# Will this change to a Trainium2 kernel pass its check?

The kernel runs 3 model parts in a row (loftr, wavlm, wan) on the 8 cores of one Trainium2 chip. It is written with Tile and Bass and kept as a source tree under src/, which a build step joins into one file. The check builds it, runs it in the instruction-level simulator with the race detector on, and compares the outputs with a reference. The source before the change passes.

## The change

~~~diff
--- a/src/common/matmul.py
+++ b/src/common/matmul.py
@@ -13,7 +13,7 @@
                 wait(t, k)
             ins = nc.tensor.matmul(
                 bank[:, t * n : (t + 1) * n],
-                lhsT=w[:, k, (first + t) * 128 : (first + t + 1) * 128],
+                lhsT=(w(k) if callable(w) else w[:, k, :])[:, (first + t) * 128 : (first + t + 1) * 128],
                 rhs=x(k) if callable(x) else x[:, k, :],
                 start=False,
                 stop=last and k == ks[-1],
--- a/src/common/norms.py
+++ b/src/common/norms.py
@@ -26,11 +26,21 @@
     h.act.then(h.nc.scalar.activation(out, x, ACT.Ln, bias=eps, scale=scale))
     return h.act.up(h.nc.scalar.activation(out, out, ACT.Exp, bias=factor, scale=-0.5))
 def gain_and_bias(h, *, x, out, gain, bias, kt, chunks=()):
-    h.dve.wait(h.dve, h.dve.n)
+    nc, act, dve = h.nc, h.act, h.dve
+    have = dve.n
+    act.wait(dve, have)
+    dve.wait(dve, have)
     for k in range(kt):
         dst = chunks[k // 3][:, k % 3, :] if chunks else out[:, k, :]
-        ins = h.nc.vector.tensor_scalar(dst, x[:, k, :], gain[:, k : k + 1], bias[:, k : k + 1], ALU.mult, ALU.add)
+        g, b = gain[:, k : k + 1], bias[:, k : k + 1]
+        if k % 3 == 2:
+            act.up(nc.scalar.activation(dst, x[:, k, :], ACT.Identity, bias=b, scale=g))
+        else:
+            ins = nc.vector.tensor_scalar(dst, x[:, k, :], g, b, ALU.mult, ALU.add)
+        if k % 3 == 1:
+            dve.up(ins)
         if chunks and k % 3 == 2:
-            h.dve.holds(chunks[k // 3], at=h.dve.up(ins))
-    return h.dve.n if chunks else h.dve.up(ins)
+            dve.holds(chunks[k // 3], at=dve.n)
+            act.holds(chunks[k // 3], at=act.n)
+    return [(dve, dve.n), (act, act.n)]
 
--- /dev/null
+++ b/src/common/warm.py
@@ -0,0 +1,6 @@
+def warm(h, k, bank, count):
+    rhs = k["ident"][:, :].unsqueeze(1).to_broadcast([128, 4, 128])
+    for _ in range(count):
+        ins = h.nc.tensor.matmul(bank[:, :], lhsT=k["ident"][:, :], rhs=rhs, start=True, stop=True)
+    return h.pe.up(ins)
+
--- a/src/loftr/attend.py
+++ b/src/loftr/attend.py
@@ -2,8 +2,9 @@
 from src.loftr.config import HEADS, KT, N, NA, PAIRS
 ALU, ACT = mybir.AluOpType, mybir.ActivationFunctionType
 BF16 = mybir.dt.bfloat16
-def inside(h, k, t):
+def inside(h, k, t, q):
     nc, pe, dve = h.nc, h.pe, h.dve
+    pe.wait(dve, q)
     mask = k["causal"][:, :].unsqueeze(1).to_broadcast([N, 6, N])
     for part in range(2):
         bank = h.bank[4 + part]
--- a/src/loftr/close.py
+++ b/src/loftr/close.py
@@ -21,7 +21,8 @@
     return norms.gain_and_bias(h, x=t["l_n"], out=t["l_h"], gain=k["vecs"][:, G_M : G_M + KT], bias=k["vecs"][:, B_M : B_M + KT], kt=KT)
 def feed_forward(h, k, t, have):
     nc, pe, act, dve = h.nc, h.pe, h.act, h.dve
-    pe.wait(dve, have)
+    for lane, count in have:
+        pe.wait(lane, count)
     hid = []
     for part in range(2):
         bank = h.bank[6 + part]
--- a/src/loftr/front.py
+++ b/src/loftr/front.py
@@ -61,33 +61,34 @@
         x = e[rows, :].rearrange("p (k n) -> p k n", **shape)
         ins = nc.vector.scalar_tensor_tensor(out, z, 1.0, x, ALU.add, ALU.max)
     return dve.up(ins)
-def project(h, s, k, t, have):
+def _weights(h, s, name):
+    def wait(tile, kk):
+        if tile == 0 and kk in (0, KT // 2):
+            h.pe.wait(*s.at["l", name, kk // (KT // 2)])
+    return wait
+def keys_values(h, s, k, t, have):
     nc, pe, act, dve = h.nc, h.pe, h.act, h.dve
     hT = t["l_h"]
-    pe.wait(dve, have)
+    for lane, count in have:
+        pe.wait(lane, count)
     pe.wait(s.small, s.small.n)
-    def weights(name):
-        def wait(tile, kk):
-            if tile == 0 and kk in (0, KT // 2):
-                pe.wait(*s.at["l", name, kk // (KT // 2)])
-        return wait
     matmul.bias_cols(nc, h.bank[3][:, 0:480], t["l_bias"][0:6, 1, :], k["pick80"], 6, N)
-    keys = pe.up(matmul.weight_cols(nc, h.bank[3], t["l_wk"], hT, range(KT), 6, N, wait=weights("k")))
-    ins = matmul.token_rows(nc, h.bank[4:6], hT, t["l_wv"], t["l_bv"], k["ones"], KT, N, 384, wait=weights("v"))
-    vals = pe.up(ins)
-    matmul.bias_cols(nc, h.bank[6][:, 0:480], t["l_bias"][0:6, 0, :], k["pick80"], 6, N)
-    qs = pe.up(matmul.weight_cols(nc, h.bank[6], t["l_wq"], hT, range(KT), 6, N, wait=weights("q")))
+    keys = pe.up(matmul.weight_cols(nc, h.bank[3], t["l_wk"], hT, range(KT), 6, N, wait=_weights(h, s, "k")))
+    vals = pe.up(matmul.token_rows(nc, h.bank[4:6], hT, t["l_wv"], t["l_bv"], k["ones"], KT, N, 384, wait=_weights(h, s, "v")))
     kT = feature_map(h, h.bank[3], keys, t["l_e1"], [(slice(0, 128), t["l_kT"][:, :, :])])
     act.wait(pe, vals)
     for part in range(2):
         src = h.bank[4 + part][0:N, 0:384].rearrange("p (a b) -> p a b", b=64)
         ins = nc.scalar.copy(t["l_v1"][:, part * 6 : part * 6 + 6, 0:64], src)
-    v1 = act.up(ins)
-    qbd = feature_map(
+    return kT, act.up(ins)
+def queries(h, k, t):
+    nc, pe = h.nc, h.pe
+    matmul.bias_cols(nc, h.bank[6][:, 0:480], t["l_bias"][0:6, 0, :], k["pick80"], 6, N)
+    qs = pe.up(matmul.weight_cols(nc, h.bank[6], t["l_wq"], t["l_h"], range(KT), 6, N))
+    return feature_map(
         h, h.bank[6], qs, t["l_e2"],
         [(slice(0, 64), t["l_qbd"][0:64, :, 0, :]), (slice(64, 128), t["l_qbd"][64:128, :, 1, :])],
     )
-    return kT, v1, qbd
 def states(h, k, t, kT, v1):
     nc, pe, act, dve = h.nc, h.pe, h.act, h.dve
     pe.wait(dve, kT)
--- a/src/loftr/layer.py
+++ b/src/loftr/layer.py
@@ -1,4 +1,5 @@
 from src.common import consts, vectors
+from src.common.warm import warm
 from src.common.lanes import GELU, LN_EXP
 from src.loftr import attend, close, front
 def _names(t, *names):
@@ -24,24 +25,28 @@
         h.pe.wait(h.pool, picks)
         h.act.wait(h.pool, zeroed)
         h.dve.wait(h.pool, zeroed)
-        kT, v1, qbd = front.project(h, s, k, t, have)
+        kT, v1 = front.keys_values(h, s, k, t, have)
         front.states(h, k, t, kT, v1)
-        h.pe.holds(*_names(t, "xrow", "kT", "knat", "v1", "h", "wk", "wv", "wq", "bias", "bv", "vrows"), *h.bank)
+        used = [*h.bank[0:6], h.bank[7]]
+        h.pe.holds(*_names(t, "xrow", "kT", "knat", "v1", "h", "wk", "wv", "bias", "bv", "vrows"), *used)
         h.pe.holds(*(k[n] for n in ("ident", "ones", "pick80")))
-        h.dve.holds(*_names(t, "xT", "c", "sq", "rs", "n", "h", "kT", "e1", "e2", "qbd", "v1", "send"), *h.bank)
+        h.dve.holds(*_names(t, "xT", "c", "sq", "rs", "n", "h", "kT", "e1", "v1", "send"), *used)
         h.dve.holds(*(k[n] for n in ("ident", "ones", "vecs")))
-        h.act.holds(*_names(t, "c", "sq", "e1", "e2", "v1", "knat", "send"), *h.bank)
-        h.pool.holds(*(k[n] for n in ("flip", "swap", "causal", "pick80", "pick64", "earlier", "every", "percore", "cols", "table", "eye")))
+        h.act.holds(*_names(t, "c", "sq", "e1", "v1", "knat", "send", "n", "h"), k["vecs"], *used)
+        h.pool.holds(t["l_qbd"], *(k[n] for n in ("flip", "swap", "causal", "pick80", "pick64", "earlier", "every", "percore", "cols", "table", "eye")))
 def inside(h, k, t):
     with h.section("loftr_inside"):
-        attend.inside(h, k, t)
-        vectors.turn(h, k["vecs"], t["l_vrows"], 12, 24, k["ident"], h.bank[6])
-        h.pe.holds(*_names(t, "kT", "qbd", "vrows"), k["ident"], *h.bank[4:7])
-        h.dve.holds(t["l_sm"], k["causal"], k["vecs"], *h.bank[4:7])
+        attend.inside(h, k, t, front.queries(h, k, t))
+        vectors.turn(h, k["vecs"], t["l_vrows"], 12, 24, k["ident"], h.bank[7])
+        warm(h, k, h.bank[3], 4)
+        h.pe.holds(*_names(t, "kT", "qbd", "vrows", "wq", "h", "bias"), k["ident"], k["pick80"], *h.bank[3:8])
+        h.act.holds(t["l_e2"])
+        h.dve.holds(*_names(t, "sm", "e2", "qbd"), k["causal"], k["vecs"], *h.bank[4:8])
 def prefix(h, k, t):
     with h.section("loftr_prefix"):
         attend.before(h, k, t)
-        h.pe.holds(t["l_got"], k["earlier"], k["every"], *h.bank[0:2])
+        warm(h, k, h.bank[7], 10)
+        h.pe.holds(t["l_got"], k["earlier"], k["every"], k["ident"], *h.bank[0:2], h.bank[7])
         h.act.holds(t["l_pre"], h.bank[0])
         h.dve.holds(t["l_pre"], h.bank[1])
 def closing(h, k, t):
@@ -54,7 +59,7 @@
         h.pe.holds(*_names(t, "sm", "v1", "qbd", "pab", "mix", "mixT", "x1b", "sq", "h", "hid", "wo", "wup", "wdown", "bias"), *h.bank)
         h.pe.holds(*(k[n] for n in ("ident", "ones", "pick80")))
         h.dve.holds(*_names(t, "rs", "mix", "x1", "xT", "c", "sq", "n", "h", "y"), k["vecs"], *h.bank)
-        h.act.holds(*_names(t, "mixT", "x1", "x1b", "c", "sq", "hid"), *h.bank)
+        h.act.holds(*_names(t, "mixT", "x1", "x1b", "c", "sq", "hid", "n", "h"), k["vecs"], *h.bank)
 def rows_out(h, k, t):
     with h.section("loftr_rows"):
         close.token_major(h, k, t)
--- a/src/schedule.py
+++ b/src/schedule.py
@@ -35,12 +35,14 @@
     wavlm.zeros(h, k, w)
     exchange.scatter(tc, (l["l_got"][:, :], l["l_send"][:, :]), pattern=exchange.ROWS)
     loftr.inside(h, k, l)
+    with h.section("small_wavlm", [s.late]):
+        wavlm_loads.small_loads(h, s.late, nc.scalar, k, w, ins)
     loftr.prefix(h, k, l)
     exchange.scatter(tc, (l["l_pab"][:, :], l["l_pre"][:, :]), pattern=exchange.ROWS)
-    with s.block(h, "stream_wavlm", gate=l["l_pab"], small=s.late):
+    with h.section("small_wan", [s.late]):
+        wan_loads.vector_rows(h, s.late, nc.scalar, k["rows2"], ins)
+    with s.block(h, "stream_wavlm", gate=l["l_pab"]):
         loftr_front.later_loads(s, l, ins, ("mdown",))
-        wavlm_loads.small_loads(h, s.late, nc.sync, k, w, ins)
-        wan_loads.vector_rows(h, s.late, nc.sync, k["rows2"], ins)
         wavlm_loads.loads(s, w, ins)
         wan_loads.slot_columns(h, s, n, ins)
     loftr.closing(h, k, l)
@@ -49,47 +51,50 @@
     wavlm.project(h, s, k, w, l["l_y"], l["l_y"][:, :, 0:NA])
     exchange.gather(tc, (flat(w["w_kg"]), flat3(w["w_ks"])), (w["w_vg"][:, :, :], w["w_vs"][:, :]))
     loftr.rows_out(h, k, l)
+    wan.keep_warm(h, k, 14)
+    wavlm.attention(h, s, k, w, l["l_y"], l["l_y"][:, :, 0:NA])
     with s.block(h, "stream_mod", gate=w["w_vg"], small=s.late):
+        wan_loads.mem_rows(s, n, ins)
         wavlm_loads.ffn_loads(s, w, ins)
         wan_loads.mod_columns(s, n, ins, 0)
         wan_loads.mod_columns(s, n, ins, 1)
         wan_loads.late_small(h, s.late, nc.sync, n, ins)
-    wavlm.attention(h, s, k, w, l["l_y"], l["l_y"][:, :, 0:NA])
     exchange.gather(tc, *((flat(w[f"w_xg{c}"]), flat3(w[f"w_nb{c}"])) for c in range(2)))
+    wan.mem_columns(h, k, n)
     wan.modulation(h, k, n)
     exchange.gather(tc, (n["n_modg"][:, :].rearrange("p (r c) -> p r c", r=8), n["n_msend"][:, :]))
     exchange.quiet_gather(tc, y0_all[:, :, :], l["l_ynat"][:, :], "R p f -> S R p f", w["w_xg1"][:, :, :, :])
     with s.block(h, "stream_cross", gate=w["w_xg1"]):
         wan_loads.cross_columns(s, n, ins)
+        wan_loads.square(s, n, ins, "cq", range(0, 1))
     wavlm.feed_forward(h, k, w)
     exchange.scatter(tc, *((flat(w[f"w_parts{c}"]), flat(w[f"w_part{c}"])) for c in range(2)))
     wan.spread(h, k, n)
-    wan.fold(h, n, range(0, 4))
-    wan.mem_columns(h, k, n)
+    wan.fold(h, n, range(0, 6))
+    wan.cross_project(h, k, n)
     with s.block(h, "stream_o", gate=w["w_parts1"]):
-        wan_loads.square(s, n, ins, "cq", range(0, 3))
+        wan_loads.square(s, n, ins, "cq", range(1, 4))
     wavlm.finish(h, k, w)
+    exchange.quiet_gather(
+        tc, n["n_kv2g"][:, :, :, :, :].rearrange("p t a r c -> p (t a) r c"), flat(n["n_kvs2"], "p t a c -> p (t a) c"),
+        "R p j c -> S p j R c", w["w_parts1"][:, :, :, :])
     wan.input_norm(h, k, n, w)
     exchange.gather(tc, (flat(n["n_ng"]), flat3(n["n_wn"])))
-    wan.fold(h, n, range(4, 6))
-    wan.cross_project(h, k, n)
-    with s.block(h, "stream_cq", gate=n["n_ng"], small=s.late):
-        wan_loads.rope_rows(h, s.late, nc.sync, n, ins)
-        wan_loads.square(s, n, ins, "cq", range(3, 4))
-        wan_loads.square(s, n, ins, "o", range(0, 2))
+    with s.block(h, "stream_cq", gate=n["n_ng"]):
+        wan_loads.square(s, n, ins, "o", range(0, 3))
+    wan.rope_tables(h, k, n)
+    wan.keep_warm(h, k, 8)
     wan.queries_keys(h, k, n)
     exchange.gather(tc, (n["n_sg"][:, :], n["n_srow"][:, :]), pattern="R p f -> S (R p) f")
-    exchange.quiet_gather(
-        tc, n["n_kv2g"][:, :, :, :, :].rearrange("p t a r c -> p (t a) r c"), flat(n["n_kvs2"], "p t a c -> p (t a) c"),
-        "R p j c -> S p j R c", n["n_sg"][:, :])
-    wan.rope_tables(h, k, n)
     wan.values_rope(h, k, n)
+    wan.keep_warm(h, k, 6, bank=5)
     with s.block(h, "stream_co", gate=n["n_sg"]):
-        wan_loads.square(s, n, ins, "o", range(2, 4))
+        wan_loads.square(s, n, ins, "o", range(3, 4))
         wan_loads.square(s, n, ins, "co", range(0, 2))
     wan.self_attention(h, k, n)
     exchange.scatter(tc, (flat(n["n_recv"]), flat(n["n_send"])))
     wan.cross_keys(h, k, n)
+    wan.keep_warm(h, k, 8)
     wan.zeros(h, n)
     wavlm.rows_out(h, k, w)
     with s.block(h, "stream_last", gate=n["n_recv"]):
@@ -99,6 +104,7 @@
         wan_loads.feed_forward(s, n, ins)
     exchange.gather(tc, *((flat(n[f"n_hg{c}"]), flat3(n[f"n_h3{c}"])) for c in range(4)))
     exchange.quiet_gather(tc, y1_all[:, :, :], w["w_ynat"][:, :], "R p f -> S R p f", n["n_hg3"][:, :, :, :])
+    wan.keep_warm(h, k, 10)
     wan.feed_forward(h, k, n)
     exchange.scatter(tc, *((flat(n[f"n_parts{c}"]), flat(n[f"n_part{c}"])) for c in range(4)))
     y0 = outs[0]
--- a/src/wan/layer.py
+++ b/src/wan/layer.py
@@ -1,5 +1,6 @@
 from src.common import ffn
 from src.common.lanes import GELU, LN_EXP
+from src.common.warm import warm
 from src.wan import close, crosskv, mod, qkv, rope, selfatt, tokens
 from src.wan.config import B_UP, KA, KB, KT, QA, QB, UP_ROWS, UP_TILES
 def _names(t, *ns):
@@ -15,6 +16,10 @@
         mod.columns(h, k, t, h.bank[7])
         h.pe.holds(*_names(t, "wmod", "sc"), h.bank[7])
         h.dve.holds(t["n_msend"], k["vecs2"], h.bank[7])
+def keep_warm(h, k, count, bank=7):
+    with h.section("warm"):
+        warm(h, k, h.bank[bank], count)
+        h.pe.holds(k["ident"], h.bank[bank])
 def mem_columns(h, k, t):
     with h.section("wan_mem"):
         crosskv.turn_mem(h, k, t, h.bank[0:3])
@@ -41,6 +46,7 @@
 def fold(h, t, rows):
     with h.section("wan_fold"):
         mod.fold(h, t, rows)
+        h.act.holds(*_names(t, "raw", "mods", "junk32"))
         h.dve.holds(*_names(t, "raw", "mods", "wf", "junk32"))
 def rope_tables(h, k, t):
     with h.section("wan_tables"):
@@ -62,12 +68,16 @@
         h.dve.holds(*_names(t, "kq", "bslot"), k["vecs2"], *h.bank[0:6])
 def values_rope(h, k, t):
     with h.section("wan_rope"):
+        done = []
+        for i, slot in enumerate((KA, KB, QA, QB)):
+            done.append(rope.rotate(
+                h, k, t, at=qkv.AT[slot], n=qkv.WIDTH[slot], bank=h.bank[i], buffer=i % 2, free=done[i - 2] if i > 1 else 0,
+                table=512 if slot == QB else 0))
         qkv.values(h, t)
-        for i, slot in enumerate((KA, KB, QA, QB)):
-            rope.rotate(h, k, t, at=qkv.AT[slot], n=qkv.WIDTH[slot], bank=h.bank[i], have=0, table=512 if slot == QB else 0)
         h.pe.holds(*_names(t, "ng", "wf", "kq"), k["swap"], *h.bank[0:4], *h.bank[6:8])
         h.act.holds(t["n_v"], *h.bank[6:8])
-        h.dve.holds(*_names(t, "v", "kq", "cs", "t1", "t2", "rot"), *h.bank[0:4], *h.bank[6:8])
+        h.pool.holds(*_names(t, "kq", "cs", "t1"))
+        h.dve.holds(*_names(t, "v", "cs", "t1", "t2", "rot"), *h.bank[0:4], *h.bank[6:8])
 def self_attention(h, k, t):
     with h.section("wan_selfatt"):
         keys, rq = selfatt.scales(h, k, t)
@@ -87,9 +97,9 @@
         x3b = tokens.cross_output(h, k, t, cmix)
         tokens.second_norm(h, k, t, x3b)
         h.table(GELU)
-        h.pe.holds(*_names(t, "mixB", "bias", "x2b", "sq", "q2p", "k2T", "p2", "pT2", "kv2g", "cmix", "wco", "x3b"))
+        h.pe.holds(*_names(t, "mixB", "bias", "x2b", "sq", "q2p", "k2T", "p2", "pT2", "kv2g", "cmix", "wco0", "wco1", "wco2", "wco3", "x3b"))
         h.pe.holds(k["pick64"], k["ones"], k["ident"], *h.bank)
-        h.act.holds(*_names(t, "x2", "x2b", "sq", "rs", "p2", "neg", "tot", "pT2", "cmix", "x3", "x3b", "c"), *h.bank)
+        h.act.holds(*_names(t, "x2", "x2b", "sq", "rs", "p2", "neg", "tot", "pT2", "cmix", "x3", "x3b", "c", "n", "mods"), *h.bank)
         h.dve.holds(*_names(t, "mixB", "x2", "mods", "q2p", "rs", "neg", "tot", "p2", "pT2", "cmix", "x3", "c", "n"), w["w_y"], *h.bank)
 def feed_forward(h, k, t):
     with h.section("wan_ffn"):
--- a/src/wan/loads.py
+++ b/src/wan/loads.py
@@ -4,6 +4,7 @@
 def slots(me):
     return (me // 2) * 3 + (me % 2) * 2, (me // 2) * 3 + 1
 def vector_rows(h, lane, engine, rows, ins):
+    lane.holds(rows)
     def up(dst, src):
         lane.up(engine.dma_start(out=dst, in_=src), 16)
     def lines(name):
@@ -20,8 +21,9 @@
     up(rows[G_CQ : G_CQ + 12, :], lines("g_cqn"))
     up(rows[G_CK : G_CK + 12, :], lines("g_ckn"))
     up(rows[B_UP : B_UP + 5, 0:112], ins["wan_b_up"].rearrange("(n p) -> n p", p=112))
+def mem_rows(s, t, ins):
+    s.halves(("n", "mem"), t["n_mem"], ins["wan_mem"], parts=1)
 def cross_columns(s, t, ins):
-    s.halves(("n", "mem"), t["n_mem"], ins["wan_mem"], parts=1)
     for i, name in enumerate(("w_ck", "w_cv")):
         s.load(t["n_wckv"][:, :, i * 192 : i * 192 + 192], weight_view(ins["wan_" + name]), t["n_wckv"])
 def mod_columns(s, t, ins, part):
@@ -35,9 +37,8 @@
         s.load(t["n_raw"][:, :, i, :], weight_view(ins["wan_" + name])[:, :, bass.ds(first * 128, 256)], t["n_raw"])
 def square(s, t, ins, name, parts):
     src = weight_view(ins["wan_w_" + name])
-    for i in parts:
-        rows = slice(3 * i, 3 * i + 3)
-        s.load(t["n_w" + name][:, rows, :], src[:, rows, :], t["n_w" + name])
+    for q in parts:
+        s.load(t[f"n_w{name}{q}"][:, :, :], src[:, 3 * q : 3 * q + 3, :], t[f"n_w{name}{q}"])
 def feed_forward(s, t, ins):
     s.load(t["n_wup"][:, :, :], weight_view(ins["wan_w_up"]), t["n_wup"])
     s.load(t["n_wdown"][:, :, :], ins["wan_w_down"].rearrange("(k p) n -> p k n", p=112), t["n_wdown"])
@@ -46,12 +47,10 @@
         lane.up(engine.dma_start(out=t["n_bias"][:, i, :], in_=ins["wan_" + name].rearrange("(n p) -> n p", p=128)), 16)
     for i, name in enumerate(("b_ck", "b_cv")):
         lane.up(engine.dma_start(out=t["n_bckv"][0:1, i * 192 : i * 192 + 192], in_=ins["wan_" + name].unsqueeze(0)), 16)
-    lane.holds(t["n_bias"], t["n_bckv"])
-def rope_rows(h, lane, engine, t, ins):
     half = h.me(engine) % 2
     for i, name in enumerate(("cos", "sin")):
         src = ins["wan_" + name].rearrange("(a p) d -> p a d", p=128)
         lane.up(engine.dma_start(out=t["n_csn"][:, i * 6 : i * 6 + 4, :], in_=src), 16)
         lane.up(engine.dma_start(out=t["n_csn"][:, i * 6 + 4 : i * 6 + 6, :], in_=src[:, bass.ds(half * 2, 2), :]), 16)
-    lane.holds(t["n_csn"])
+    lane.holds(t["n_bias"], t["n_bckv"], t["n_csn"])
 
--- a/src/wan/mod.py
+++ b/src/wan/mod.py
@@ -49,15 +49,20 @@
     dve.then(ins)
     return dve.up(nc.vector.tensor_tensor(t["n_bslot"][:, 0:6], t["n_bslot"][:, 0:6], k["vecs2"][:, B_SLOT : B_SLOT + 6], ALU.add))
 def fold(h, t, rows):
-    nc, dve = h.nc, h.dve
-    half = h.me(nc.vector) % 2
+    nc, act, dve = h.nc, h.act, h.dve
     wf = t["n_wf"][:, :, :, :].rearrange("p k (a e) c -> p k a e c", e=2)
+    halves = [h.me(e) % 2 for e in (nc.scalar, nc.vector)]
+    done = []
     for kk in rows:
         for slot in range(2):
-            at = half * 128 if slot == 0 else (1 - half) * 128
-            top, low = (t["n_raw"][:, i, :, bass.ds(at, 128)] for i in (kk, 6 + kk))
+            at = [x * 128 if slot == 0 else (1 - x) * 128 for x in halves]
+            low = t["n_raw"][:, 6 + kk, :, bass.ds(at[0], 128)]
+            top = t["n_raw"][:, kk, :, bass.ds(at[1], 128)]
             tmp = t["n_junk32"][:, slot, :, :]
-            dve.then(nc.vector.tensor_scalar(tmp, low, t["n_mods"][:, SCALE1 + 6 + kk : SCALE1 + 7 + kk], None, ALU.mult))
-            dve.then(nc.vector.scalar_tensor_tensor(
-                wf[:, kk, :, slot, :], top, t["n_mods"][:, SCALE1 + kk : SCALE1 + kk + 1], tmp, ALU.mult, ALU.add))
+            if len(done) > 1:
+                act.wait(dve, done[-2])
+            have = act.up(nc.scalar.activation(tmp, low, ACT.Copy, scale=t["n_mods"][:, SCALE1 + 6 + kk : SCALE1 + 7 + kk]))
+            dve.wait(act, have)
+            done.append(dve.up(nc.vector.scalar_tensor_tensor(
+                wf[:, kk, :, slot, :], top, t["n_mods"][:, SCALE1 + kk : SCALE1 + kk + 1], tmp, ALU.mult, ALU.add)))
 
--- a/src/wan/plan.py
+++ b/src/wan/plan.py
@@ -1,9 +1,9 @@
 from src.common.arena import BF16, F32
 ROWS = [
     ("n_wmod", [128, 12, 1152], BF16, "W1", 36864),
-    ("n_wo", [128, 12, 1536], BF16, "W1", 0),
-    ("n_wcq", [128, 12, 1536], BF16, "W1", 36864),
-    ("n_wco", [128, 12, 1536], BF16, "W2", 0),
+    *((f"n_wo{q}", [128, 3, 1536], BF16, "W1", 9216 * q) for q in range(4)),
+    *((f"n_wcq{q}", [128, 3, 1536], BF16, "W1", 36864 + 9216 * q) for q in range(4)),
+    *((f"n_wco{q}", [128, 3, 1536], BF16, "W2", 9216 * q) for q in range(4)),
     ("n_wup", [128, 12, 560], BF16, "W1", 0),
     ("n_wdown", [112, 5, 1536], BF16, "W1", 13440),
     *((f"n_hg{c}", [128, 8, 3, 64], BF16, "W1", 36864 + 3072 * c) for c in range(4)),
@@ -32,14 +32,14 @@
     ("n_bckv", [1, 384], BF16, "CK", 8544),
     ("n_wn", [128, 6, 64], BF16, "AC", 29888),
     ("n_ng", [128, 8, 6, 64], BF16, "W2", 18432),
-    ("n_csn", [128, 12, 64], BF16, "AC", 35264),
+    ("n_csn", [128, 12, 64], BF16, "W1", 64512),
     ("n_dup", [128, 12, 128], BF16, "W2", 24576),
     ("n_cs", [128, 2, 768], BF16, "WM", 24576),
     ("n_kq", [128, 1792], BF16, "WM", 0),
     ("n_rot", [128, 1792], BF16, "WM", 3584),
     ("n_sqr", [128, 2, 512], BF16, "WM", 7168),
-    ("n_t1", [128, 512], BF16, "WM", 9216),
-    ("n_t2", [128, 512], BF16, "WM", 10240),
+    ("n_t1", [128, 2, 512], BF16, "WM", 9216),
+    ("n_t2", [128, 2, 512], BF16, "AC", 33472),
     ("n_rk", [128, 512], F32, "WM", 11264),
     ("n_p", [128, 3, 512], BF16, "WM", 13312),
     ("n_v", [128, 4, 256], BF16, "WM", 16384),
--- a/src/wan/rope.py
+++ b/src/wan/rope.py
@@ -14,15 +14,17 @@
         lane, copy = (act, nc.scalar.copy) if b else (dve, nc.vector.tensor_copy)
         lane.wait(pe, turned)
         lane.up(copy(t["n_cs"][:, b, :], view))
-def rotate(h, k, t, *, at, n, bank, have, table=0):
-    nc, pe, dve = h.nc, h.pe, h.dve
+def rotate(h, k, t, *, at, n, bank, buffer, free, table=0):
+    nc, pe, dve, pool = h.nc, h.pe, h.dve, h.pool
     x = t["n_kq"][:, at : at + n]
-    pe.wait(dve, have)
     done = pe.up(nc.tensor.matmul(bank[:, 0:n], lhsT=k["swap"][:, :], rhs=x, start=True, stop=True))
     cos, sin = (t["n_cs"][:, i, table : table + n] for i in (0, 1))
-    dve.wait(dve, dve.n)
-    nc.vector.tensor_tensor(t["n_t1"][:, 0:n], x, cos, ALU.mult)
+    t1, t2 = (t[name][:, buffer, 0:n] for name in ("n_t1", "n_t2"))
+    pool.wait(dve, free)
+    first = pool.up(nc.gpsimd.tensor_tensor(t1, x, cos, ALU.mult))
     dve.wait(pe, done)
-    dve.then(nc.vector.tensor_tensor(t["n_t2"][:, 0:n], bank[:, 0:n], sin, ALU.mult))
-    return dve.up(nc.vector.tensor_tensor(t["n_rot"][:, at : at + n], t["n_t1"][:, 0:n], t["n_t2"][:, 0:n], ALU.add))
+    dve.wait(dve, free)
+    dve.then(nc.vector.tensor_tensor(t2, bank[:, 0:n], sin, ALU.mult))
+    dve.wait(pool, first)
+    return dve.up(nc.vector.tensor_tensor(t["n_rot"][:, at : at + n], t1, t2, ALU.add))
 
--- a/src/wan/tokens.py
+++ b/src/wan/tokens.py
@@ -5,6 +5,8 @@
 ALU, ACT = mybir.AluOpType, mybir.ActivationFunctionType
 def tiles(bank, n=N):
     return bank[:, 0 : 6 * n].rearrange("p (k n) -> p k n", n=n)
+def quarters(t, name):
+    return lambda k: t[f"n_w{name}{k // 3}"][:, k % 3, :]
 def gated(h, t, *, banks, done, gate, base, out):
     nc, dve = h.nc, h.dve
     counts = []
@@ -26,9 +28,9 @@
         j, i = divmod(head, 3)
         return t["n_mixB"][:, j, :] if i == 1 else recv[:, 2 * j + i // 2, 0, :]
     done = matmul.square(
-        h, banks=h.bank[2:4], w=t["n_wo"], x=mix, bias=t["n_bias"][:, 0, :], pick=k["pick64"],
+        h, banks=h.bank[2:4], w=quarters(t, "o"), x=mix, bias=t["n_bias"][:, 0, :], pick=k["pick64"],
         ready=[lambda: pe.wait(dve, mixB), lambda: None])
-    pe.holds(t["n_wo"], t["n_recv"], at=done[1])
+    pe.holds(*(t[f"n_wo{q}"] for q in range(4)), t["n_recv"], at=done[1])
     x2 = gated(h, t, banks=h.bank[2:4], done=done, gate=GATE1, base=lambda b: y, out="n_x2")
     counts = []
     for b in range(2):
@@ -39,9 +41,9 @@
     nc, pe, act, dve = h.nc, h.pe, h.act, h.dve
     banks = h.bank[5:7]
     done = matmul.square(
-        h, banks=banks, w=t["n_wcq"], x=t["n_x2b"], bias=t["n_bias"][:, 1, :], pick=k["pick64"],
+        h, banks=banks, w=quarters(t, "cq"), x=t["n_x2b"], bias=t["n_bias"][:, 1, :], pick=k["pick64"],
         ready=halves(lambda c: pe.wait(act, c), x2b))
-    pe.holds(t["n_wcq"], at=done[1])
+    pe.holds(*(t[f"n_wcq{q}"] for q in range(4)), at=done[1])
     total = h.bank[7][:, 0:N]
     for b, bank in enumerate(banks):
         act.wait(pe, done[b])
@@ -91,7 +93,7 @@
 def cross_output(h, k, t, cmix):
     nc, pe, act, dve = h.nc, h.pe, h.act, h.dve
     done = matmul.square(
-        h, banks=h.bank[2:4], w=t["n_wco"], x=t["n_cmix"], bias=t["n_bias"][:, 2, :], pick=k["pick64"],
+        h, banks=h.bank[2:4], w=quarters(t, "co"), x=t["n_cmix"], bias=t["n_bias"][:, 2, :], pick=k["pick64"],
         ready=halves(lambda c: pe.wait(*c), cmix))
     x3b = []
     for b in range(2):
--- a/src/wavlm/attend.py
+++ b/src/wavlm/attend.py
@@ -5,10 +5,10 @@
 def window_attention(h, s, k, t):
     nc, pe, act, dve = h.nc, h.pe, h.act, h.dve
     first = (h.me(nc.tensor) // 4) * 4
-    window = h.me(nc.scalar) // 4
+    window = h.me(nc.sync) // 4
     vg = t["w_vg"][:, :, :].rearrange("p (w a b) f -> p w a b f", w=2, a=2)
     for b in range(2):
-        s.v.up(nc.scalar.dma_start(out=t["w_vn"][b * 64 : b * 64 + 64, :, :], in_=vg[:, window, :, b, :]), 16)
+        s.v.up(nc.sync.dma_start(out=t["w_vn"][b * 64 : b * 64 + 64, :, :], in_=vg[:, window, :, b, :]), 16)
     s.v.holds(t["w_vn"], t["w_vg"])
     def score(pair, out):
         nc.tensor.matmul(out, lhsT=k["flip"][:, :], rhs=t["w_pos"][:, pair, :], start=True, stop=False, skip_group_check=True)
--- a/src/wavlm/close.py
+++ b/src/wavlm/close.py
@@ -22,7 +22,8 @@
     act.wait(dve, x1)
     x1b = act.up(nc.scalar.copy(t["w_x1b"][:, :, :], t["w_x1"][:, :, :]))
     have = _norm(h, k, t, "w_x1", "w_x1b", x1b, G_A, B_A, "w_n")
-    act.wait(dve, have)
+    act.wait(*have[0])
+    act.wait(*have[1])
     for c in range(2):
         act.holds(t[f"w_nb{c}"], at=act.up(nc.scalar.copy(t[f"w_nb{c}"][:, :, :], t["w_n"][:, 3 * c : 3 * c + 3, :])))
 def finish(h, k, t):
--- a/src/wavlm/layer.py
+++ b/src/wavlm/layer.py
@@ -29,7 +29,7 @@
         h.table(GELU)
         h.pe.holds(*_names(t, "kg", "qbd", "pos", "p", "vn", "pT", "mixT", "wo", "bias", "x1b", "sq"), *used)
         h.pe.holds(*(k[n] for n in ("ident", "flip", "pick64", "ones")))
-        h.act.holds(*_names(t, "p", "pT", "neg", "sum", "mixT", "x1", "x1b", "c", "sq", "rs", "n"), *used)
+        h.act.holds(*_names(t, "p", "pT", "neg", "sum", "mixT", "x1", "x1b", "c", "sq", "rs", "n"), k["vecs2"], *used)
         h.dve.holds(*_names(t, "p", "pT", "neg", "sum", "vn", "mixT", "x1", "c", "rs", "n"), src, k["vecs2"], *used)
 def feed_forward(h, k, t):
     with h.section("wavlm_ffn"):
@@ -47,7 +47,7 @@
         close.finish(h, k, t)
         h.pe.holds(*_names(t, "parts0", "parts1", "bias", "x2b", "sq"), k["pick64"], k["ident"], k["ones"], *used)
         h.dve.holds(*_names(t, "x2", "n", "c", "rs", "y"), k["vecs2"], *used)
-        h.act.holds(*_names(t, "x2", "x2b", "c", "sq", "rs"), *used)
+        h.act.holds(*_names(t, "x2", "x2b", "c", "sq", "rs", "y"), k["vecs2"], *used)
 def rows_out(h, k, t):
     with h.section("wavlm_rows"):
         close.token_major(h, k, t)
~~~

## Review

The change moves tiles, splits weights, reorders streams and shares norm work between two engines. How does the schedule order the sections and stream blocks before the change?

~~~text
$ cat -n src/schedule.py | sed -n '1,80p'
1	from src.common import consts, exchange
2	from src.common.arena import Arena, BF16
3	from src.common.lanes import Hands, Lane
4	from src.common.stream import Stream
5	from src.loftr import front as loftr_front
6	from src.loftr import layer as loftr
7	from src.loftr import plan as loftr_plan
8	from src.loftr.config import NA, NB
9	from src.wan import layer as wan
10	from src.wan import loads as wan_loads
11	from src.wan import plan as wan_plan
12	from src.wavlm import layer as wavlm
13	from src.wavlm import plan as wavlm_plan
14	from src.wavlm import qkv as wavlm_loads
15	def flat(t, pattern="p a b c -> p a (b c)"):
16	    return t[:, :, :, :].rearrange(pattern)
17	def flat3(t):
18	    return t[:, :, :].rearrange("p a b -> p (a b)")
19	def run(tc, ins, outs):
20	    nc = tc.nc
21	    arena = Arena(nc)
22	    h = Hands(tc)
23	    s = Stream(tc)
24	    s.small, s.rows, s.late, s.v = (Lane(tc, None, n) for n in ("small", "rows", "late", "v"))
25	    k = arena.plan(consts.ROWS)
26	    l, w, n = arena.plan(loftr_plan.ROWS), arena.plan(wavlm_plan.ROWS), arena.plan(wan_plan.ROWS)
27	    ins = {name: v[:] for name, v in ins.items()}
28	    ins["table"] = nc.inline_tensor(consts.table_data(), name="table_in")[:, :]
29	    ins["percore"] = nc.inline_tensor(consts.per_core_data().reshape(8 * 128, consts.PER_CORE), name="percore_in")[:, :]
30	    y0_all = nc.dram_tensor("y0_all", [8, 80, 768], BF16)
31	    y1_all = nc.dram_tensor("y1_all", [8, 64, 768], BF16)
32	    loftr.opening(h, s, k, l, ins)
33	    with s.block(h, "stream_loftr"):
34	        loftr_front.later_loads(s, l, ins, ("o", "mup"))
35	    wavlm.zeros(h, k, w)
36	    exchange.scatter(tc, (l["l_got"][:, :], l["l_send"][:, :]), pattern=exchange.ROWS)
37	    loftr.inside(h, k, l)
38	    loftr.prefix(h, k, l)
39	    exchange.scatter(tc, (l["l_pab"][:, :], l["l_pre"][:, :]), pattern=exchange.ROWS)
40	    with s.block(h, "stream_wavlm", gate=l["l_pab"], small=s.late):
41	        loftr_front.later_loads(s, l, ins, ("mdown",))
42	        wavlm_loads.small_loads(h, s.late, nc.sync, k, w, ins)
43	        wan_loads.vector_rows(h, s.late, nc.sync, k["rows2"], ins)
44	        wavlm_loads.loads(s, w, ins)
45	        wan_loads.slot_columns(h, s, n, ins)
46	    loftr.closing(h, k, l)
47	    wavlm.vector_table(h, k, w)
48	    wan.cond(h, k, n)
49	    wavlm.project(h, s, k, w, l["l_y"], l["l_y"][:, :, 0:NA])
50	    exchange.gather(tc, (flat(w["w_kg"]), flat3(w["w_ks"])), (w["w_vg"][:, :, :], w["w_vs"][:, :]))
51	    loftr.rows_out(h, k, l)
52	    with s.block(h, "stream_mod", gate=w["w_vg"], small=s.late):
53	        wavlm_loads.ffn_loads(s, w, ins)
54	        wan_loads.mod_columns(s, n, ins, 0)
55	        wan_loads.mod_columns(s, n, ins, 1)
56	        wan_loads.late_small(h, s.late, nc.sync, n, ins)
57	    wavlm.attention(h, s, k, w, l["l_y"], l["l_y"][:, :, 0:NA])
58	    exchange.gather(tc, *((flat(w[f"w_xg{c}"]), flat3(w[f"w_nb{c}"])) for c in range(2)))
59	    wan.modulation(h, k, n)
60	    exchange.gather(tc, (n["n_modg"][:, :].rearrange("p (r c) -> p r c", r=8), n["n_msend"][:, :]))
61	    exchange.quiet_gather(tc, y0_all[:, :, :], l["l_ynat"][:, :], "R p f -> S R p f", w["w_xg1"][:, :, :, :])
62	    with s.block(h, "stream_cross", gate=w["w_xg1"]):
63	        wan_loads.cross_columns(s, n, ins)
64	    wavlm.feed_forward(h, k, w)
65	    exchange.scatter(tc, *((flat(w[f"w_parts{c}"]), flat(w[f"w_part{c}"])) for c in range(2)))
66	    wan.spread(h, k, n)
67	    wan.fold(h, n, range(0, 4))
68	    wan.mem_columns(h, k, n)
69	    with s.block(h, "stream_o", gate=w["w_parts1"]):
70	        wan_loads.square(s, n, ins, "cq", range(0, 3))
71	    wavlm.finish(h, k, w)
72	    wan.input_norm(h, k, n, w)
73	    exchange.gather(tc, (flat(n["n_ng"]), flat3(n["n_wn"])))
74	    wan.fold(h, n, range(4, 6))
75	    wan.cross_project(h, k, n)
76	    with s.block(h, "stream_cq", gate=n["n_ng"], small=s.late):
77	        wan_loads.rope_rows(h, s.late, nc.sync, n, ins)
78	        wan_loads.square(s, n, ins, "cq", range(3, 4))
79	        wan_loads.square(s, n, ins, "o", range(0, 2))
80	    wan.queries_keys(h, k, n)
~~~

The schedule's first 80 lines showed the old order: inside, prefix, stream blocks and exchanges. Which tiles lie in regions W1, W2, WM, AC and CK of the wan plan, with which offsets and sizes?

~~~text
$ cat -n src/wan/plan.py | sed -n '1,72p'
1	from src.common.arena import BF16, F32
2	ROWS = [
3	    ("n_wmod", [128, 12, 1152], BF16, "W1", 36864),
4	    ("n_wo", [128, 12, 1536], BF16, "W1", 0),
5	    ("n_wcq", [128, 12, 1536], BF16, "W1", 36864),
6	    ("n_wco", [128, 12, 1536], BF16, "W2", 0),
7	    ("n_wup", [128, 12, 560], BF16, "W1", 0),
8	    ("n_wdown", [112, 5, 1536], BF16, "W1", 13440),
9	    *((f"n_hg{c}", [128, 8, 3, 64], BF16, "W1", 36864 + 3072 * c) for c in range(4)),
10	    *((f"n_part{c}", [128, 8, 3, 64], BF16, "W1", 49152 + 3072 * c) for c in range(4)),
11	    *((f"n_parts{c}", [128, 8, 3, 64], BF16, "W1", 61440 + 3072 * c) for c in range(4)),
12	    ("n_raw", [128, 12, 3, 256], BF16, "WM", 0),
13	    ("n_wckv", [128, 12, 384], BF16, "WM", 18432),
14	    ("n_wf", [128, 6, 6, 128], BF16, "WF", 0),
15	    ("n_mem", [128, 2, 1536], BF16, "W1", 18432),
16	    ("n_memT", [128, 12, 256], BF16, "W1", 24576),
17	    ("n_junk", [128, 1536], BF16, "W2", 27648),
18	    ("n_junk32", [128, 2, 3, 128], F32, "W2", 30720),
19	    ("n_kvs2", [128, 2, 2, 192], BF16, "AC", 23744),
20	    ("n_kv2g", [128, 2, 2, 8, 192], BF16, "AC", 0),
21	    ("n_k2T", [128, 12, 256], BF16, "AC", 12288),
22	    ("n_modg", [128, 72], F32, "CK", 15456),
23	    ("n_mods", [128, 72], F32, "CK", 15744),
24	    ("n_sc", [128, 12], BF16, "CK", 16032),
25	    ("n_mod0", [128, 12], BF16, "CK", 16064),
26	    ("n_bslot", [128, 8], F32, "CK", 16096),
27	    ("n_btmp", [128, 6], F32, "CK", 16320),
28	    ("n_msend", [128, 9], F32, "CK", 16160),
29	    ("n_gg", [128, 12], F32, "CK", 16224),
30	    ("n_r2", [128, 2], F32, "CK", 16288),
31	    ("n_bias", [12, 4, 128], BF16, "CK", 7264),
32	    ("n_bckv", [1, 384], BF16, "CK", 8544),
33	    ("n_wn", [128, 6, 64], BF16, "AC", 29888),
34	    ("n_ng", [128, 8, 6, 64], BF16, "W2", 18432),
35	    ("n_csn", [128, 12, 64], BF16, "AC", 35264),
36	    ("n_dup", [128, 12, 128], BF16, "W2", 24576),
37	    ("n_cs", [128, 2, 768], BF16, "WM", 24576),
38	    ("n_kq", [128, 1792], BF16, "WM", 0),
39	    ("n_rot", [128, 1792], BF16, "WM", 3584),
40	    ("n_sqr", [128, 2, 512], BF16, "WM", 7168),
41	    ("n_t1", [128, 512], BF16, "WM", 9216),
42	    ("n_t2", [128, 512], BF16, "WM", 10240),
43	    ("n_rk", [128, 512], F32, "WM", 11264),
44	    ("n_p", [128, 3, 512], BF16, "WM", 13312),
45	    ("n_v", [128, 4, 256], BF16, "WM", 16384),
46	    ("n_pT", [128, 4, 768], BF16, "WM", 18432),
47	    ("n_srow", [1, 1024], BF16, "AC", 25280),
48	    ("n_sg", [8, 1024], BF16, "AC", 31424),
49	    ("n_neg", [128, 6], F32, "AC", 23296),
50	    ("n_tot", [128, 6], F32, "AC", 23328),
51	    ("n_rq", [128, 6], F32, "AC", 23360),
52	    ("n_send", [128, 8, 2, 64], BF16, "AC", 18432),
53	    ("n_recv", [128, 8, 2, 64], BF16, "AC", 20480),
54	    ("n_mixB", [128, 4, 64], BF16, "AC", 22784),
55	    ("n_x2", [128, 12, 64], F32, "W2", 36864),
56	    ("n_x2b", [128, 12, 64], BF16, "W2", 39936),
57	    ("n_x3", [128, 12, 64], F32, "W2", 41472),
58	    ("n_x3b", [128, 12, 64], BF16, "W2", 44544),
59	    ("n_q2p", [128, 6, 4, 64], BF16, "WM", 0),
60	    ("n_p2", [128, 6, 256], BF16, "WM", 3072),
61	    ("n_pT2", [128, 12, 128], BF16, "WM", 6144),
62	    ("n_cmix", [128, 12, 64], BF16, "WM", 9216),
63	    ("n_c", [128, 12, 64], F32, "WM", 10752),
64	    ("n_sq", [128, 12, 64], BF16, "WM", 13824),
65	    ("n_n", [128, 12, 64], BF16, "WM", 15360),
66	    *((f"n_h3{c}", [128, 3, 64], BF16, "WM", 16896 + 384 * c) for c in range(4)),
67	    ("n_rs", [128, 64], F32, "AC", 22528),
68	    ("n_hid", [112, 5, 512], BF16, "WM", 18432),
69	    ("n_y", [128, 12, 64], BF16, "WM", 0),
70	    ("n_ynat", [128, 768], BF16, "WM", 3072),
71	    ("n_yall", [128, 8, 768], BF16, "AC", 0),
72	]
~~~

The changed n_csn (W1, 64512, 12*64*2 = 1536 bytes) starts exactly where n_wcq3 starts, 36864 + 3*9216 = 64512; that is hazard one, as stream_o now loads part 3. A further hazard: split-engine norms. What does src/wan/rope.py read from n_csn?

~~~text
$ cat -n src/wan/rope.py | sed -n '1,27p'
1	from concourse import mybir
2	ALU = mybir.AluOpType
3	BF16 = mybir.dt.bfloat16
4	def tables(h, k, t, banks):
5	    nc, pe, act, dve = h.nc, h.pe, h.act, h.dve
6	    out = t["n_dup"][:, :, :].rearrange("p a (i u) -> p a i u", u=2)
7	    dup = dve.up(nc.vector.tensor_copy(out, t["n_csn"][:, :, :].unsqueeze(3).to_broadcast([128, 12, 64, 2])))
8	    pe.wait(dve, dup)
9	    for b, bank in enumerate(banks):
10	        view = bank[:, 0:384].bitcast(BF16)
11	        for i in range(6):
12	            ins = nc.tensor.transpose(view[:, i * 128 : i * 128 + 128], t["n_dup"][:, b * 6 + i, :], k["ident"][:, :])
13	        turned = pe.up(ins)
14	        lane, copy = (act, nc.scalar.copy) if b else (dve, nc.vector.tensor_copy)
15	        lane.wait(pe, turned)
16	        lane.up(copy(t["n_cs"][:, b, :], view))
17	def rotate(h, k, t, *, at, n, bank, have, table=0):
18	    nc, pe, dve = h.nc, h.pe, h.dve
19	    x = t["n_kq"][:, at : at + n]
20	    pe.wait(dve, have)
21	    done = pe.up(nc.tensor.matmul(bank[:, 0:n], lhsT=k["swap"][:, :], rhs=x, start=True, stop=True))
22	    cos, sin = (t["n_cs"][:, i, table : table + n] for i in (0, 1))
23	    dve.wait(dve, dve.n)
24	    nc.vector.tensor_tensor(t["n_t1"][:, 0:n], x, cos, ALU.mult)
25	    dve.wait(pe, done)
26	    dve.then(nc.vector.tensor_tensor(t["n_t2"][:, 0:n], bank[:, 0:n], sin, ALU.mult))
27	    return dve.up(nc.vector.tensor_tensor(t["n_rot"][:, at : at + n], t["n_t1"][:, 0:n], t["n_t2"][:, 0:n], ALU.add))
~~~

rope.tables reads n_csn in its first copy (src/wan/rope.py line 7), in section wan_tables. Which pages in docs describe overlapping tensors and stale or unwritten reads, so that the kind of failure can be named?

~~~text
$ grep -rnE 'done=|overlap|stale|uninit|unwritten|another tensor|alloc_sbuf_tensor_at' docs
(library or docs, not printed)
~~~

The search pointed to docs/trainium-docs/programming-models/02-tile.md lines 118 to 149. What does that page promise about entry waits, engines, and tiles that lie over each other?

~~~text
$ cat -n docs/trainium-docs/programming-models/02-tile.md | sed -n '114,178p'
(library or docs, not printed)
~~~

For sections with done=, 02-tile.md line 154 counts tensors as aliases if alloc_sbuf_tensor_at put them on shared bytes under different names (a tensor with a self-built SBTensorHandle is not one), and says Tile orders accesses to aliases outside a section's body and at its edges. Which counts does gain_and_bias in norms.py return and what do its neighbours wait for?

~~~text
$ cat -n src/common/norms.py | sed -n '1,35p'
1	from concourse import mybir
2	ALU = mybir.AluOpType
3	ACT = mybir.ActivationFunctionType
4	def over_tiles(ap, kt):
5	    return ap.unsqueeze(1).to_broadcast([ap.shape[0], kt, ap.shape[-1]])
6	def center_and_scale(h, *, x, xb, ready, ones, banks, c, sq, rs, out, kt, n, eps):
7	    nc, pe, act, dve = h.nc, h.pe, h.act, h.dve
8	    d = float(kt * 128)
9	    b0, b1 = (b[:, 0:n] for b in banks)
10	    for k in range(kt):
11	        ready(k)
12	        ins = nc.tensor.matmul(b0, lhsT=ones, rhs=xb[:, k, :], start=k == 0, stop=k == kt - 1)
13	    summed = pe.up(ins)
14	    dve.wait(pe, summed)
15	    centred = dve.up(nc.vector.scalar_tensor_tensor(c, over_tiles(b0, kt), -1.0 / d, x, ALU.mult, ALU.add))
16	    act.wait(dve, centred)
17	    squared = act.up(nc.scalar.activation(sq, c, ACT.Square))
18	    pe.wait(act, squared)
19	    for k in range(kt):
20	        ins = nc.tensor.matmul(b1, lhsT=ones, rhs=sq[:, k, :], start=k == 0, stop=k == kt - 1)
21	    act.wait(pe, pe.up(ins))
22	    scale = rsqrt(h, rs, b1, 1.0 / d, eps)
23	    dve.wait(act, scale)
24	    return dve.up(nc.vector.tensor_tensor(out, c, over_tiles(rs, kt), ALU.mult))
25	def rsqrt(h, out, x, scale, eps, factor=0.0):
26	    h.act.then(h.nc.scalar.activation(out, x, ACT.Ln, bias=eps, scale=scale))
27	    return h.act.up(h.nc.scalar.activation(out, out, ACT.Exp, bias=factor, scale=-0.5))
28	def gain_and_bias(h, *, x, out, gain, bias, kt, chunks=()):
29	    h.dve.wait(h.dve, h.dve.n)
30	    for k in range(kt):
31	        dst = chunks[k // 3][:, k % 3, :] if chunks else out[:, k, :]
32	        ins = h.nc.vector.tensor_scalar(dst, x[:, k, :], gain[:, k : k + 1], bias[:, k : k + 1], ALU.mult, ALU.add)
33	        if chunks and k % 3 == 2:
34	            h.dve.holds(chunks[k // 3], at=h.dve.up(ins))
35	    return h.dve.n if chunks else h.dve.up(ins)
~~~

norms.py line 35 returns a count. Which callers of gain_and_bias and its wrappers are there over the whole of src, and how do they use the returned count, which the change turns into a list?

~~~text
$ grep -rnE 'gain_and_bias|_norm\(|feed_forward\(|\.input_norm|x3b\b|chunks=' src
src/wan/tokens.py:96:    x3b = []
src/wan/tokens.py:102:        x3b.append(act.up(nc.scalar.copy(t["n_x3b"][:, cols, :], t["n_x3"][:, cols, :])))
src/wan/tokens.py:103:    return x3b
src/wan/tokens.py:104:def second_norm(h, k, t, x3b):
src/wan/tokens.py:106:        h, x=t["n_x3"][:, :, :], xb=t["n_x3b"], ready=lambda i: i % 6 or h.pe.wait(h.act, x3b[i // 6]), ones=k["ones"][:, :],
src/wan/tokens.py:110:    return norms.gain_and_bias(
src/wan/tokens.py:112:        chunks=[t[f"n_h3{c}"] for c in range(4)])
src/wan/layer.py:51:def input_norm(h, k, t, w):
src/wan/layer.py:53:        close.input_norm(h, k, t, w, lambda i: None)
src/wan/layer.py:87:        x3b = tokens.cross_output(h, k, t, cmix)
src/wan/layer.py:88:        tokens.second_norm(h, k, t, x3b)
src/wan/layer.py:90:        h.pe.holds(*_names(t, "mixB", "bias", "x2b", "sq", "q2p", "k2T", "p2", "pT2", "kv2g", "cmix", "wco", "x3b"))
src/wan/layer.py:92:        h.act.holds(*_names(t, "x2", "x2b", "sq", "rs", "p2", "neg", "tot", "pT2", "cmix", "x3", "x3b", "c"), *h.bank)
src/wan/layer.py:94:def feed_forward(h, k, t):
src/wan/close.py:6:def input_norm(h, k, t, w, ready):
src/wan/plan.py:58:    ("n_x3b", [128, 12, 64], BF16, "W2", 44544),
src/wan/loads.py:41:def feed_forward(s, t, ins):
src/wavlm/layer.py:34:def feed_forward(h, k, t):
src/wavlm/close.py:6:def _norm(h, k, t, x, xb, count, gain, bias, out):
src/wavlm/close.py:12:    return norms.gain_and_bias(h, x=t["w_c"], out=t[out], gain=k["vecs2"][:, gain : gain + KT], bias=k["vecs2"][:, bias : bias + KT], kt=KT)
src/wavlm/close.py:24:    have = _norm(h, k, t, "w_x1", "w_x1b", x1b, G_A, B_A, "w_n")
src/wavlm/close.py:37:    _norm(h, k, t, "w_x2", "w_x2b", x2b, G_M, B_M, "w_y")
src/schedule.py:64:    wavlm.feed_forward(h, k, w)
src/schedule.py:72:    wan.input_norm(h, k, n, w)
src/schedule.py:99:        wan_loads.feed_forward(s, n, ins)
src/schedule.py:102:    wan.feed_forward(h, k, n)
src/common/norms.py:28:def gain_and_bias(h, *, x, out, gain, bias, kt, chunks=()):
src/loftr/layer.py:23:        have = front.first_norm(h, k, t, x)
src/loftr/layer.py:51:        have = close.second_norm(h, k, t, x1b)
src/loftr/layer.py:53:        y = close.feed_forward(h, k, t, have)
src/loftr/close.py:15:def second_norm(h, k, t, x1b):
src/loftr/close.py:21:    return norms.gain_and_bias(h, x=t["l_n"], out=t["l_h"], gain=k["vecs"][:, G_M : G_M + KT], bias=k["vecs"][:, B_M : B_M + KT], kt=KT)
src/loftr/close.py:22:def feed_forward(h, k, t, have):
src/loftr/front.py:43:def first_norm(h, k, t, have):
src/loftr/front.py:50:    return norms.gain_and_bias(h, x=t["l_n"], out=t["l_h"], gain=k["vecs"][:, G_A : G_A + KT], bias=k["vecs"][:, B_A : B_A + KT], kt=KT)
~~~

norms.py line 35 and its wrappers return counts that loftr and wavlm/close line 24 consume. In src/loftr/plan.py, do the loftr tiles placed in W1 reach up to the new offset 64512 of n_csn?

~~~text
$ cat -n src/loftr/plan.py | sed -n '1,37p'
1	from src.common.arena import BF16, F32
2	ROWS = [
3	    ("l_wk", [128, 6, 768], BF16, "W1", 0),
4	    ("l_wv", [128, 6, 768], BF16, "W1", 9216),
5	    ("l_wq", [128, 6, 768], BF16, "W1", 18432),
6	    ("l_wo", [128, 6, 768], BF16, "W1", 27648),
7	    ("l_wup", [128, 6, 1536], BF16, "W1", 36864),
8	    ("l_wdown", [128, 12, 768], BF16, "W1", 55296),
9	    ("l_bias", [12, 5, 128], BF16, "CK", 7264),
10	    ("l_bv", [1, 768], BF16, "CK", 8544),
11	    ("l_vrows", [128, 128], BF16, "CK", 10080),
12	    ("l_xrow", [80, 768], BF16, "AC", 1856),
13	    ("l_xT", [128, 6, 80], BF16, "AC", 3392),
14	    ("l_c", [128, 6, 80], F32, "AC", 4352),
15	    ("l_sq", [128, 6, 80], BF16, "AC", 6272),
16	    ("l_rs", [128, 80], F32, "AC", 7232),
17	    ("l_n", [128, 6, 80], BF16, "AC", 7552),
18	    ("l_h", [128, 6, 80], BF16, "AC", 8512),
19	    ("l_kT", [128, 6, 80], BF16, "AC", 9472),
20	    ("l_e1", [128, 480], F32, "AC", 10432),
21	    ("l_e2", [128, 480], F32, "AC", 12352),
22	    ("l_qbd", [128, 6, 2, 80], BF16, "AC", 14272),
23	    ("l_v1", [80, 12, 65], BF16, "AC", 16192),
24	    ("l_knat", [80, 768], BF16, "AC", 17760),
25	    ("l_send", [128, 780], BF16, "AC", 19296),
26	    ("l_got", [128, 780], BF16, "AC", 26496),
27	    ("l_pre", [128, 780], BF16, "AC", 28064),
28	    ("l_pab", [128, 780], BF16, "AC", 29632),
29	    ("l_sm", [80, 12, 80], BF16, "AC", 33344),
30	    ("l_x1", [128, 6, 80], F32, "AC", 36864),
31	    ("l_mix", [80, 768], BF16, "AC", 10432),
32	    ("l_mixT", [128, 6, 80], BF16, "AC", 12352),
33	    ("l_x1b", [128, 6, 80], BF16, "AC", 17760),
34	    ("l_hid", [128, 12, 80], BF16, "AC", 20864),
35	    ("l_y", [128, 6, 80], BF16, "AC", 22784),
36	    ("l_ynat", [80, 768], BF16, "AC", 23744),
37	]
~~~

src/loftr/plan.py puts l_wdown at W1 55296, up to 55296 + 12*768*2 = 73728; it is read in loftr's closing, and n_csn is loaded later. Which lib lines say whether a read of bytes now written under another tensor is an error?

~~~text
$ grep -rnE 'other tensor|different tensor|another (allocation|tile|buffer)|ShadowMemory|last written|wrote .* since|foreign|check_stale|mismatch.*read|was freed|after.*free' lib/concourse
(library or docs, not printed)
~~~

The search pointed to lib/concourse/bass_interp_rust.pyi lines 446-462, on which tensor wrote the bytes. What exactly happens there on a read of another tensor's bytes?

~~~text
$ cat -n lib/concourse/bass_interp_rust.pyi | sed -n '440,485p'
(library or docs, not printed)
~~~

The pyi lines 461-464 say that, with check_uninitialized_reads on (the default), a read of unwritten bytes or of bytes last written through another tensor raises. Does square in src/common/matmul.py hand its w argument on untouched, so that the callable quarters reach weight_cols?

~~~text
$ cat -n src/common/matmul.py | sed -n '1,48p'
1	from concourse import mybir
2	BF16 = mybir.dt.bfloat16
3	def bias_cols(nc, out, bias, pick, tiles, n, first=0):
4	    rows = bias.shape[0]
5	    return nc.tensor.matmul(
6	        out, lhsT=bias, rhs=pick[0:rows, first : first + tiles, 0:n], start=True, stop=False, skip_group_check=True
7	    )
8	def weight_cols(nc, bank, w, x, ks, tiles, n, first=0, wait=None, last=True):
9	    ins = None
10	    for t in range(tiles):
11	        for k in ks:
12	            if wait is not None:
13	                wait(t, k)
14	            ins = nc.tensor.matmul(
15	                bank[:, t * n : (t + 1) * n],
16	                lhsT=w[:, k, (first + t) * 128 : (first + t + 1) * 128],
17	                rhs=x(k) if callable(x) else x[:, k, :],
18	                start=False,
19	                stop=last and k == ks[-1],
20	                skip_group_check=True,
21	            )
22	    return ins
23	def transposes(nc, outs, ins, identity):
24	    last = None
25	    for o, i in zip(outs, ins):
26	        last = nc.tensor.transpose(o, i, identity)
27	    return last
28	def token_rows(nc, banks, x, w, bias, ones, kt, n, width, wait=None):
29	    for i, bank in enumerate(banks):
30	        cols = slice(i * width, (i + 1) * width)
31	        out = bank[0:n, 0:width]
32	        nc.tensor.matmul(out, lhsT=ones[0:1, 0:n], rhs=bias[0:1, cols], start=True, stop=False)
33	        for k in range(kt):
34	            if wait is not None:
35	                wait(i, k)
36	            ins = nc.tensor.matmul(out, lhsT=x[:, k, 0:n], rhs=w[:, k, cols], start=False, stop=k == kt - 1)
37	    return ins
38	def square(h, *, banks, w, x, bias, pick, ready, n=64):
39	    counts = []
40	    for b, bank in enumerate(banks):
41	        bias_cols(h.nc, bank[:, 0 : 6 * n], bias, pick, 6, n, first=6 * b)
42	    for half in range(2):
43	        ready[half]()
44	        for b, bank in enumerate(banks):
45	            ins = weight_cols(h.nc, bank, w, x, range(6 * half, 6 * half + 6), 6, n, first=6 * b, last=half == 1)
46	            if half:
47	                counts.append(h.pe.up(ins))
48	    return counts
~~~

square passes w on (matmul.py line 45). Which lines in src name n_csn, the late lane or the rope tables, so that no other reload of the tables can follow the load of n_wcq3?

~~~text
$ grep -rnE 'csn|rope_tables|rope_rows|s\.late|rope\.tables' src
src/wan/layer.py:45:def rope_tables(h, k, t):
src/wan/layer.py:47:        rope.tables(h, k, t, h.bank[4:6])
src/wan/layer.py:50:        h.dve.holds(*_names(t, "csn", "dup", "cs"), h.bank[4])
src/wan/rope.py:7:    dup = dve.up(nc.vector.tensor_copy(out, t["n_csn"][:, :, :].unsqueeze(3).to_broadcast([128, 12, 64, 2])))
src/wan/plan.py:35:    ("n_csn", [128, 12, 64], BF16, "AC", 35264),
src/wan/loads.py:50:def rope_rows(h, lane, engine, t, ins):
src/wan/loads.py:54:        lane.up(engine.dma_start(out=t["n_csn"][:, i * 6 : i * 6 + 4, :], in_=src), 16)
src/wan/loads.py:55:        lane.up(engine.dma_start(out=t["n_csn"][:, i * 6 + 4 : i * 6 + 6, :], in_=src[:, bass.ds(half * 2, 2), :]), 16)
src/wan/loads.py:56:    lane.holds(t["n_csn"])
src/schedule.py:24:    s.small, s.rows, s.late, s.v = (Lane(tc, None, n) for n in ("small", "rows", "late", "v"))
src/schedule.py:40:    with s.block(h, "stream_wavlm", gate=l["l_pab"], small=s.late):
src/schedule.py:42:        wavlm_loads.small_loads(h, s.late, nc.sync, k, w, ins)
src/schedule.py:43:        wan_loads.vector_rows(h, s.late, nc.sync, k["rows2"], ins)
src/schedule.py:52:    with s.block(h, "stream_mod", gate=w["w_vg"], small=s.late):
src/schedule.py:56:        wan_loads.late_small(h, s.late, nc.sync, n, ins)
src/schedule.py:76:    with s.block(h, "stream_cq", gate=n["n_ng"], small=s.late):
src/schedule.py:77:        wan_loads.rope_rows(h, s.late, nc.sync, n, ins)
src/schedule.py:85:    wan.rope_tables(h, k, n)
~~~

The csn list shows one reader, rope.py line 7, and the pyi lines 461-464 say that, with check_uninitialized_reads on (the default), a read of bytes last written through another tensor raises. Does the changed kernel stop at that read, or before it?

## Verdict

1. The change moves n_csn from AC 35264 to W1 64512 (12*64*2 = 1536 bytes), splits n_wcq into quarters and loads n_csn in stream_mod.
2. Before, n_csn lay in AC and rope_rows loaded it in stream_cq, ahead of rope_tables; n_wcq part 3 did not touch AC.
3. Now n_wcq3 starts at W1 36864 + 3*9216 = 64512, the first byte of n_csn. The new schedule loads n_csn in stream_mod, n_wcq1 to n_wcq3 in stream_o, and calls rope_tables after stream_cq. No reload of n_csn follows.
4. If the two tiles are aliases in the sense of 02-tile.md line 154 and the sections use done=, Tile orders their accesses at the section edges. So the wcq3 load likely follows the n_csn load, and the copy at rope.py line 7 likely follows wcq3; a race is not the likely stop.
5. By bass_interp_rust.pyi lines 461-464, a read of bytes last written through another tensor raises while check_uninitialized_reads is on, as it is by default.
6. Closed: norms run x to out with waits on both lanes; square passes w on (matmul.py 45); n_wmod ends at 36864 + 27648 = 64512; l_wdown is read in loftr's closing, before stream_mod.
7. Open: a cycle among moved sections, the new engine shares and the second queue was not worked through in full; it weighs less. The read of n_csn is likely the stop.

Forecast: bad read.

## The check

~~~text
tile_stack_loftr_wavlm_wan.py: 37 modules, 1865 lines
E   concourse.bass_interp.WorkerFailure: Worker process crashed during simulation: 1 (exit code 1), 2 (exit code 1), 3 (exit code 1), 4 (exit code 1), 5 (exit code 1), 6 (exit code 1), 7 (exit code 1), 8 (exit code 1)
E   Worker 1 raised RuntimeError: Attempt to read data for sbuf tensor timed_kernel/n_csn_233 (id: 146) accessed memory that's potentially conflicting with
E     - timed_kernel/n_wcq3_191 (debug: Some(OpDebugInfo(OpDebugInfoData { op_name: None, tensorizer_id: None, filename: Some("tile_stack_loftr_wavlm_wan.py"), lineno: Some(25), bass_funcname: Some("common_arena__Arena.place"), kernel_name: Some("test_tile_stack_loftr_wavlm_wan:timed_kernel"), 
E    [len(self.mem_ids) = 185]
E   caused by RuntimeError: in instruction I-1850: OpDebugInfo(OpDebugInfoData { op_name: None, tensorizer_id: None, filename: Some("tile_stack_loftr_wavlm_wan.py"), lineno: Some(1132), bass_funcname: Some("wan_rope__tables"), kernel_name: Some("test_tile_stack_loftr_wavlm_wan:timed_kernel"), 
E   (The other workers' errors are in this exception's `raised`, and on stderr.)
1 failed
~~~

## Finding the cause

The check names n_csn read over n_wcq3 in rope tables, as weighed. W1 30720 to 32256 lies past n_memT (24576 + 12*256*2 = 30720) and inside n_wo3 (27648 to 36864), which stream_co loads. Which placements over the whole of src lie in W1?

~~~text
$ grep -rnE '"W1"|W1=' src
src/wan/plan.py:3:    ("n_wmod", [128, 12, 1152], BF16, "W1", 36864),
src/wan/plan.py:4:    *((f"n_wo{q}", [128, 3, 1536], BF16, "W1", 9216 * q) for q in range(4)),
src/wan/plan.py:5:    *((f"n_wcq{q}", [128, 3, 1536], BF16, "W1", 36864 + 9216 * q) for q in range(4)),
src/wan/plan.py:7:    ("n_wup", [128, 12, 560], BF16, "W1", 0),
src/wan/plan.py:8:    ("n_wdown", [112, 5, 1536], BF16, "W1", 13440),
src/wan/plan.py:9:    *((f"n_hg{c}", [128, 8, 3, 64], BF16, "W1", 36864 + 3072 * c) for c in range(4)),
src/wan/plan.py:10:    *((f"n_part{c}", [128, 8, 3, 64], BF16, "W1", 49152 + 3072 * c) for c in range(4)),
src/wan/plan.py:11:    *((f"n_parts{c}", [128, 8, 3, 64], BF16, "W1", 61440 + 3072 * c) for c in range(4)),
src/wan/plan.py:15:    ("n_mem", [128, 2, 1536], BF16, "W1", 18432),
src/wan/plan.py:16:    ("n_memT", [128, 12, 256], BF16, "W1", 24576),
src/wan/plan.py:35:    ("n_csn", [128, 12, 64], BF16, "W1", 64512),
src/common/arena.py:3:SIZES = dict(W1=73728, W2=46080, WM=27648, WF=9216, CK=16384, AC=38912)
src/loftr/plan.py:3:    ("l_wk", [128, 6, 768], BF16, "W1", 0),
src/loftr/plan.py:4:    ("l_wv", [128, 6, 768], BF16, "W1", 9216),
src/loftr/plan.py:5:    ("l_wq", [128, 6, 768], BF16, "W1", 18432),
src/loftr/plan.py:6:    ("l_wo", [128, 6, 768], BF16, "W1", 27648),
src/loftr/plan.py:7:    ("l_wup", [128, 6, 1536], BF16, "W1", 36864),
src/loftr/plan.py:8:    ("l_wdown", [128, 12, 768], BF16, "W1", 55296),
~~~

The list of W1 placements shows n_wo3 at 9216*3 = 27648. In the changed schedule, which stream loads n_wo3 and does it stand after rope_tables?

~~~text
$ cat -n src/schedule.py | sed -n '46,104p'
46	        wavlm_loads.loads(s, w, ins)
47	        wan_loads.slot_columns(h, s, n, ins)
48	    loftr.closing(h, k, l)
49	    wavlm.vector_table(h, k, w)
50	    wan.cond(h, k, n)
51	    wavlm.project(h, s, k, w, l["l_y"], l["l_y"][:, :, 0:NA])
52	    exchange.gather(tc, (flat(w["w_kg"]), flat3(w["w_ks"])), (w["w_vg"][:, :, :], w["w_vs"][:, :]))
53	    loftr.rows_out(h, k, l)
54	    wan.keep_warm(h, k, 14)
55	    wavlm.attention(h, s, k, w, l["l_y"], l["l_y"][:, :, 0:NA])
56	    with s.block(h, "stream_mod", gate=w["w_vg"], small=s.late):
57	        wan_loads.mem_rows(s, n, ins)
58	        wavlm_loads.ffn_loads(s, w, ins)
59	        wan_loads.mod_columns(s, n, ins, 0)
60	        wan_loads.mod_columns(s, n, ins, 1)
61	        wan_loads.late_small(h, s.late, nc.sync, n, ins)
62	    exchange.gather(tc, *((flat(w[f"w_xg{c}"]), flat3(w[f"w_nb{c}"])) for c in range(2)))
63	    wan.mem_columns(h, k, n)
64	    wan.modulation(h, k, n)
65	    exchange.gather(tc, (n["n_modg"][:, :].rearrange("p (r c) -> p r c", r=8), n["n_msend"][:, :]))
66	    exchange.quiet_gather(tc, y0_all[:, :, :], l["l_ynat"][:, :], "R p f -> S R p f", w["w_xg1"][:, :, :, :])
67	    with s.block(h, "stream_cross", gate=w["w_xg1"]):
68	        wan_loads.cross_columns(s, n, ins)
69	        wan_loads.square(s, n, ins, "cq", range(0, 1))
70	    wavlm.feed_forward(h, k, w)
71	    exchange.scatter(tc, *((flat(w[f"w_parts{c}"]), flat(w[f"w_part{c}"])) for c in range(2)))
72	    wan.spread(h, k, n)
73	    wan.fold(h, n, range(0, 6))
74	    wan.cross_project(h, k, n)
75	    with s.block(h, "stream_o", gate=w["w_parts1"]):
76	        wan_loads.square(s, n, ins, "cq", range(1, 4))
77	    wavlm.finish(h, k, w)
78	    exchange.quiet_gather(
79	        tc, n["n_kv2g"][:, :, :, :, :].rearrange("p t a r c -> p (t a) r c"), flat(n["n_kvs2"], "p t a c -> p (t a) c"),
80	        "R p j c -> S p j R c", w["w_parts1"][:, :, :, :])
81	    wan.input_norm(h, k, n, w)
82	    exchange.gather(tc, (flat(n["n_ng"]), flat3(n["n_wn"])))
83	    with s.block(h, "stream_cq", gate=n["n_ng"]):
84	        wan_loads.square(s, n, ins, "o", range(0, 3))
85	    wan.rope_tables(h, k, n)
86	    wan.keep_warm(h, k, 8)
87	    wan.queries_keys(h, k, n)
88	    exchange.gather(tc, (n["n_sg"][:, :], n["n_srow"][:, :]), pattern="R p f -> S (R p) f")
89	    wan.values_rope(h, k, n)
90	    wan.keep_warm(h, k, 6, bank=5)
91	    with s.block(h, "stream_co", gate=n["n_sg"]):
92	        wan_loads.square(s, n, ins, "o", range(3, 4))
93	        wan_loads.square(s, n, ins, "co", range(0, 2))
94	    wan.self_attention(h, k, n)
95	    exchange.scatter(tc, (flat(n["n_recv"]), flat(n["n_send"])))
96	    wan.cross_keys(h, k, n)
97	    wan.keep_warm(h, k, 8)
98	    wan.zeros(h, n)
99	    wavlm.rows_out(h, k, w)
100	    with s.block(h, "stream_last", gate=n["n_recv"]):
101	        wan_loads.square(s, n, ins, "co", range(2, 4))
102	    wan.token_stages(h, k, n, w)
103	    with s.block(h, "stream_ffn"):
104	        wan_loads.feed_forward(s, n, ins)
~~~

The changed schedule loads n_wo3 in stream_co (line 92), after rope_tables (line 85). Which lines use l_wo and n_memT, the other tiles near W1 30720?

~~~text
$ grep -rnE 'l_wo\b|"wo"|memT|l_wup|n_wo' src
src/wan/tokens.py:33:    pe.holds(*(t[f"n_wo{q}"] for q in range(4)), t["n_recv"], at=done[1])
src/wan/layer.py:26:        h.pe.holds(*_names(t, "mem", "memT"), k["ident"], *h.bank[0:3])
src/wan/layer.py:27:        h.act.holds(t["n_memT"], h.bank[1])
src/wan/layer.py:28:        h.dve.holds(t["n_memT"], h.bank[0], h.bank[2])
src/wan/layer.py:32:        h.pe.holds(*_names(t, "memT", "wckv", "bckv"), k["ones"], *h.bank[3:5])
src/wan/crosskv.py:19:        have = lane.up(copy(t["n_memT"][:, b * 4 : b * 4 + 4, :], view.rearrange("p (k r) -> p k r", r=256)))
src/wan/crosskv.py:27:            ins = nc.tensor.matmul(out, lhsT=t["n_memT"][:, kk, tt * 128 : tt * 128 + 128], rhs=t["n_wckv"][:, kk, :], start=False, stop=kk == 11)
src/wan/plan.py:4:    *((f"n_wo{q}", [128, 3, 1536], BF16, "W1", 9216 * q) for q in range(4)),
src/wan/plan.py:16:    ("n_memT", [128, 12, 256], BF16, "W1", 24576),
src/wavlm/layer.py:30:        h.pe.holds(*_names(t, "kg", "qbd", "pos", "p", "vn", "pT", "mixT", "wo", "bias", "x1b", "sq"), *used)
src/loftr/layer.py:59:        h.pe.holds(*_names(t, "sm", "v1", "qbd", "pab", "mix", "mixT", "x1b", "sq", "h", "hid", "wo", "wup", "wdown", "bias"), *h.bank)
src/loftr/close.py:10:    done = pe.up(matmul.weight_cols(nc, h.bank[5], t["l_wo"], t["l_mixT"], range(KT), 6, N))
src/loftr/close.py:30:        done = pe.up(matmul.weight_cols(nc, bank, t["l_wup"], t["l_h"], range(KT), 6, N, first=part * 6))
src/loftr/plan.py:6:    ("l_wo", [128, 6, 768], BF16, "W1", 27648),
src/loftr/plan.py:7:    ("l_wup", [128, 6, 1536], BF16, "W1", 36864),
~~~

All W1 placements are listed: over 30720 to 32256 lie l_wo (loftr close.py line 10, before stream_mod) and n_wo3 (27648 to 36864, loaded at schedule line 92 after rope_tables at line 85). Does the check accept n_csn at W1 30720, behind n_memT?

The message names a read of n_csn that meets bytes of n_wcq3, in rope.tables. The change set n_csn to W1 64512 (src/wan/plan.py line 35), the byte where n_wcq3 begins: 36864 + 3*9216 = 64512. late_small loads n_csn in stream_mod (schedule line 61), stream_o then loads n_wcq1 to n_wcq3 (line 76), and rope_tables reads n_csn at line 85, so the tables are gone. W1 30720 is free from l_wo's last read in loftr_close until n_wo3 is loaded in stream_co at line 92; n_memT ends there, at 24576 + 6144 = 30720, and n_csn ends at 32256.

~~~diff
--- a/src/wan/plan.py
+++ b/src/wan/plan.py
@@ -32,7 +32,7 @@
     ("n_bckv", [1, 384], BF16, "CK", 8544),
     ("n_wn", [128, 6, 64], BF16, "AC", 29888),
     ("n_ng", [128, 8, 6, 64], BF16, "W2", 18432),
-    ("n_csn", [128, 12, 64], BF16, "W1", 64512),
+    ("n_csn", [128, 12, 64], BF16, "W1", 30720),
     ("n_dup", [128, 12, 128], BF16, "W2", 24576),
     ("n_cs", [128, 2, 768], BF16, "WM", 24576),
     ("n_kq", [128, 1792], BF16, "WM", 0),
~~~

The conflict between n_csn and n_wcq3 should be gone, since the new bytes are written by stream_mod and next by stream_co, behind the read in rope_tables. The check will likely pass; a further fault later in the run, hidden until now by this stop, is the remaining risk.

~~~text
tile_stack_loftr_wavlm_wan.py: 37 modules, 1865 lines
Relative error of output 0 in the simulator: 3.018e-03
Relative error of output 1 in the simulator: 8.437e-03
Relative error of output 2 in the simulator: 8.072e-03
1 passed
~~~

## Why

In the changed src/wan/plan.py, n_csn was placed at W1 64512, the byte where n_wcq3 starts (36864 + 3*9216). In src/schedule.py, late_small loaded n_csn in stream_mod, square then loaded n_wcq3 in stream_o, and only afterwards did rope_tables read n_csn. The first run stopped in wan_rope__tables, reporting a read of n_csn potentially conflicting with n_wcq3. Moving n_csn alone to W1 30720, with the schedule unchanged, gave a pass. There n_memT ends at 30720, and n_wo3, which covers n_csn's bytes, is loaded in stream_co, after rope_tables. The runs did not try other orders or places. In these runs, n_csn failed where n_wcq3 was loaded over it between its own load and its read, and held where no other tile was loaded over it in that interval.

Read before the verdict: src/schedule.py:1-80, src/wan/plan.py:1-72, src/wan/rope.py:1-27, docs/trainium-docs/programming-models/02-tile.md:114-178, src/common/norms.py:1-35, src/loftr/plan.py:1-37, lib/concourse/bass_interp_rust.pyi:440-485, src/common/matmul.py:1-48.
